# Will this change to a Trainium2 kernel pass its check?

The kernel runs 4 model parts in a row (eva02, gmlpl, whispd, pythia410) on the 8 cores of one Trainium2 chip. It is written with Tile and Bass and kept as a source tree under src/, which a build step joins into one file. The check builds it, runs it in the instruction-level simulator with the race detector on, and compares the outputs with a reference. The source before the change passes.

## The change

~~~diff
--- a/src/eva02/attention.py
+++ b/src/eva02/attention.py
@@ -143,5 +143,4 @@
         self.urge_rows()
         self.run(self.n + 1 - self.round)
         self.env.fill.put(self.s, len(self.env.fill.first), (7, 6, 1, 0))
-        warm(self.env, self.s, self.k, 4)
 
--- a/src/gmlpl/output.py
+++ b/src/gmlpl/output.py
@@ -21,7 +21,7 @@
     return [x, y]
 def own_rows(env, s, p, k, w, x, pair):
     ps = Halves(env.arena, pair, c.OWN, 384)
-    ticks = sum_rows(env, s, k, ps, w.land, w.n, 16, [(k.ones[:, :c.OWN], p.bout), (k.ident[:c.OWN, :c.OWN], x)])
-    s.keep(ticks[-1], w.land, p.bout, k.picks[16][0], k.ident, k.ones)
-    copy_halves(env, s, ps, ticks, w.out)
+    ticks = sum_rows(env, s, k, ps, w.land, w.n, 16, [(k.ones[:, :c.OWN], p.bout), (k.ident[:c.OWN, :c.OWN], x[:c.OWN, :c.D])])
+    s.keep(ticks[-1], w.land, p.bout, k.picks[16][0], k.ident, k.ones, x)
+    return lambda: copy_halves(env, s, ps, ticks, w.out)
 
--- a/src/gmlpl/steps.py
+++ b/src/gmlpl/steps.py
@@ -59,8 +59,7 @@
             s.keep(t, w.part)
 def finish(env, k, p, wave, x, pair):
     with Section(env, f"gmlp_out_{wave}") as s:
-        output.own_rows(env, s, p, k, p.w[wave], x[:c.OWN, :c.D], pair)
-        s.keep(s.now("pe"), x)
+        output.own_rows(env, s, p, k, p.w[wave], x, pair)()
 def store(env, w):
     rows = slice(w.tokens.start, w.tokens.stop)
     env.nc.sync.dma_start(out=env.outs[1][rows, :].rearrange("(i p) d -> i p d", p=128), in_=env.y1[w.tiles[0]:w.tiles[-1] + 1])
--- a/src/pythia410/steps.py
+++ b/src/pythia410/steps.py
@@ -20,11 +20,14 @@
         output.gelu(env, s, p, 3, up)
         attention.place(env, s, p, k, 6, got, [ha, hm])
         prime(env, s, k, Act.Exp)
-def attend(env, k, p):
+def attend(env, k, p, beside):
     with Section(env, "pythia_attend") as s:
         output.down(env, s, p, 0, 0, None)
         x, y = attention.weights(env, s, p, k, (5, 6, 2), None, lambda: output.down(env, s, p, 0, 1, None))
-        output.attention(env, s, p, 0, attention.values(env, s, p, k, (4, 5), x, y))
+        t = attention.values(env, s, p, k, (4, 5), x, y)
+        last = beside(s)
+        output.attention(env, s, p, 0, t)
+        last()
 def finish(env, k, p, idle=0):
     with Section(env, "pythia_out") as s:
         warm(env, s, k, idle)
--- a/src/schedule.py
+++ b/src/schedule.py
@@ -16,6 +16,7 @@
 from src.gmlpl import load as gload
 from src.gmlpl import steps as gmlp
 from src.gmlpl.enter import OwnNorm
+from src.gmlpl.output import own_rows
 from src.gmlpl.pieces import Enter, Pieces as GmlpPieces
 from src.gmlpl.plan import Plan as GmlpPlan
 from src.pythia410 import cache as pcache
@@ -56,10 +57,10 @@
         for part in ea.xn:
             m.gather(part[:], SPREAD, a=16)
     gload.rows(env, g, stream, after=ea.rows[-1])
+    wload.attention_weights(env, w, stream)
     with meet(env, "b", eb.land[:]) as m:
         eva.attend(env, pipe)
         m.scatter(eb.part[:], a=16)
-    wload.attention_weights(env, w, stream, after=eb.land)
     with meet(env, "a", ea.st_all[:]) as m:
         eva.gate_and_sums(env, k, e, 2)
         m.gather(ea.st_rows[:], STATS)
@@ -90,9 +91,8 @@
         m.gather(ga.st_rows[:], STATS)
     wenter.residual_rows(env, w)
     eva.store(env, ea)
-    pload.down(env, q, stream, 0)
+    wload.ffn_weights(env, w, stream)
     wload.output_weights(env, w, stream, "o", after=ga.st_all)
-    wload.ffn_weights(env, w, stream)
     gmlp.project_main(env, k, g, "a")
     eva.collect_hidden(env, k, e, "b")
     down = EvaPieces(env, e, k, eb)
@@ -144,7 +144,8 @@
         pythia.turn_keys(env, k, q, pcache.CHUNKS[3:], (4, 5), (0, 1, 2))
         whisp.finish(env, k, w)
         m.gather(w.y2own[:], whisp.TO_ALL)
-    pload.values(env, q, stream, 0, after=w.y)
+    pload.down(env, q, stream, 0, after=w.y)
+    pload.values(env, q, stream, 0)
     pload.values(env, q, stream, 1)
     eva.finish_rest(env, k, e, 1)
     pcache.tables(env, q)
@@ -155,11 +156,10 @@
         eva.pieces(env, len(env.fill.left))
         m.scatter(gb.part[:], a=16)
         m.gather(eb.out[:], TO_DRAM, a=16)
-        pythia.attend(env, k, q)
-        m.scatter(q.part[:], whisp.TO_OWNERS, a=pc.OWN)
         whisp.store(env, w)
         eva.store(env, eb)
-        gmlp.finish(env, k, g, "b", eb.out, 2)
+        pythia.attend(env, k, q, lambda s: own_rows(env, s, g, k, gb, eb.out, 1))
+        m.scatter(q.part[:], whisp.TO_OWNERS, a=pc.OWN)
         m.gather(gb.out[:], TO_DRAM, a=16)
         pythia.finish(env, k, q)
         m.gather(q.yown[:], whisp.TO_ALL)
~~~

## Review

Nothing has been printed yet beyond the change itself, which reorders weight loads, moves the gMLP output rows of wave b into the Pythia attention section and drops a warm call. This look asks in what order the sections, gathers, scatters and loads stand in the first part of src/schedule.py.

~~~text
$ cat -n src/schedule.py | sed -n '1,80p'
1	from concourse import mybir
2	from concourse.mybir import dt
3	from src.common.constants import Constants
4	from src.common.env import Env
5	from src.common.exchange import SPREAD, STATS, meet
6	from src.common.stream import Stream
7	from src.common.warm import Fill
8	from src.eva02 import config as ec
9	from src.eva02 import load as eload
10	from src.eva02 import steps as eva
11	from src.eva02.attention import Pipeline
12	from src.eva02.ffn import LastSlot, normalize
13	from src.eva02.pieces import Pieces as EvaPieces
14	from src.eva02.plan import Plan as EvaPlan
15	from src.gmlpl import config as gc
16	from src.gmlpl import load as gload
17	from src.gmlpl import steps as gmlp
18	from src.gmlpl.enter import OwnNorm
19	from src.gmlpl.pieces import Enter, Pieces as GmlpPieces
20	from src.gmlpl.plan import Plan as GmlpPlan
21	from src.pythia410 import cache as pcache
22	from src.pythia410 import config as pc
23	from src.pythia410 import load as pload
24	from src.pythia410 import steps as pythia
25	from src.pythia410.plan import Plan as PythiaPlan
26	from src.whispd import config as wc
27	from src.whispd import enter as wenter
28	from src.whispd import load as wload
29	from src.whispd import steps as whisp
30	from src.whispd.plan import Plan as WhispPlan
31	from src.whispd.source import Source
32	ZONES = (("const", 1792), ("front", 43520), ("main", 22528), ("wave_a", 33920), ("wave_b", 44288), ("side", 58496), ("link", 8192))
33	ORDERED = {mybir.EngineType.PE, mybir.EngineType.Activation, mybir.EngineType.DVE, mybir.EngineType.Pool}
34	TO_DRAM = "R (b a) d -> S b (R a) d"
35	def program(env, k, stream, e, g, w, q):
36	    ea, eb, ga, gb = e.w["a"], e.w["b"], g.w["a"], g.w["b"]
37	    pipe = Pipeline(env, e, k, 2)
38	    e.cols2.clear(env)
39	    w.cols.clear(env)
40	    eload.first(env, e, stream)
41	    wload.mask(env, w)
42	    eload.second(env, e, stream)
43	    wload.source(env, w, stream)
44	    eva.project(env, k, e, pipe)
45	    Source(env, w, k, env.fill)
46	    eload.third(env, e, stream)
47	    with meet(env, "a", ea.land[:]) as m:
48	        eva.attend(env, pipe, 4, turn_over=True)
49	        m.scatter(ea.part[:], a=16)
50	    gload.win(env, g, stream, after=ea.land)
51	    eva.columns(env, k, e.cols2, w.cols, warmers=5)
52	    k.select(env)
53	    with meet(env, "a", *[r[:] for r in ea.rows]) as m:
54	        eva.attend(env, pipe, 3)
55	        eva.own_rows(env, k, e, pipe)
56	        for part in ea.xn:
57	            m.gather(part[:], SPREAD, a=16)
58	    gload.rows(env, g, stream, after=ea.rows[-1])
59	    with meet(env, "b", eb.land[:]) as m:
60	        eva.attend(env, pipe)
61	        m.scatter(eb.part[:], a=16)
62	    wload.attention_weights(env, w, stream, after=eb.land)
63	    with meet(env, "a", ea.st_all[:]) as m:
64	        eva.gate_and_sums(env, k, e, 2)
65	        m.gather(ea.st_rows[:], STATS)
66	    eva.low(env, e, "a")
67	    with meet(env, "b", eb.rows[0][:]) as m:
68	        eva.own_norm(env, k, e, "b", 2)
69	        m.gather(eb.xn[0][:], SPREAD, a=16)
70	    eva.pieces(env, 3, (7, 6, 0))
71	    gload.wout(env, g, stream, after=eb.rows[0])
72	    with meet(env, "a", ea.land[:]) as m:
73	        eva.down(env, k, e, "a")
74	        m.scatter(ea.part[:], a=16)
75	    eva.gate_and_seeds(env, k, e, 1)
76	    with meet(env, "a", *[r[:] for r in ga.rows], env.y0[0:2]) as m:
77	        eva.finish(env, k, e, "a", 1, OwnNorm(env, ga))
78	        for part in ga.xn:
79	            m.gather(part[:], SPREAD, a=16)
80	        m.gather(ea.out[:], TO_DRAM, a=16)
~~~

Lines 1 to 80 of src/schedule.py showed the first sections and that wload.attention_weights stands at line 62 with after=eb.land, after the wave b meet of lines 59 to 61. This look asks in what order the loads and sections that the change moves stand in the rest of src/schedule.py.

~~~text
$ cat -n src/schedule.py | sed -n '81,160p'
81	    last = LastSlot(env, e, k, eb, 0)
82	    with meet(env, "b", eb.st_all[:]) as m:
83	        eva.gate(env, k, e, "b", [1], (0, 2))
84	        eva.gate_last(env, last)
85	        gmlp.ahead(env, k, g)
86	        eva.finish_last(env, last)
87	        m.gather(eb.st_rows[:], STATS)
88	    with meet(env, "a", ga.st_all[:]) as m:
89	        gmlp.project_in(env, k, g, "a", main=False)
90	        m.gather(ga.st_rows[:], STATS)
91	    wenter.residual_rows(env, w)
92	    eva.store(env, ea)
93	    pload.down(env, q, stream, 0)
94	    wload.output_weights(env, w, stream, "o", after=ga.st_all)
95	    wload.ffn_weights(env, w, stream)
96	    gmlp.project_main(env, k, g, "a")
97	    eva.collect_hidden(env, k, e, "b")
98	    down = EvaPieces(env, e, k, eb)
99	    down.down(env.fill)
100	    with meet(env, "a", w.land[:, 0, :], ga.land[:], w.xb[:], env.y1[0:2], eb.land[:, 0:2, :], w.mg[:]) as m:
101	        gmlp.mix(env, k, g, lambda s: normalize(env, s, eb, None))
102	        m.scatter(g.part3[:], whisp.TO_OWNERS, a=wc.OWN)
103	        gmlp.partials(env, k, g)
104	        m.scatter(ga.part[:], a=16)
105	        whisp.enter_rows(env, k, w, g.bout, 1)
106	        m.gather(w.y1[:], whisp.TO_ALL)
107	        eva.pieces(env, 2, (7, 5))
108	        gmlp.finish(env, k, g, "a", ea.out, 1)
109	        m.gather(ga.out[:], TO_DRAM, a=16)
110	        pload.keys(env, q, stream, pcache.CHUNKS[:3], after=w.xb)
111	        whisp.self_norm(env, k, w)
112	        m.scatter(eb.part[:, 0:2, :], a=16)
113	        whisp.self_attend(env, k, w)
114	        m.gather(w.mix[:], STATS)
115	    down.rest(env.fill)
116	    enter = Enter(env, g, k, gb)
117	    with meet(env, "a", gb.rows[0][:], w.pays[:]) as m:
118	        norm = OwnNorm(env, gb)
119	        eva.finish(env, k, e, "b", 2, norm)
120	        whisp.cross_enter(env, k, w, lambda s: norm.apply(s, eb.out, None))
121	        m.gather(gb.xn[0][:], SPREAD, a=16)
122	        whisp.cross_attend(env, k, w)
123	        m.scatter(w.pay[:], "R (S a) n -> S a R n", a=wc.OWN)
124	    wload.output_weights(env, w, stream, "co", after=w.mixt)
125	    pload.keys(env, q, stream, pcache.CHUNKS[3:])
126	    pload.attention_weights(env, q, stream, after=w.pays)
127	    pload.down(env, q, stream, 1)
128	    with meet(env, "a", w.xn[:], gb.st_all[:], eb.land[:, 2:3, :]) as m:
129	        whisp.join(env, k, w, enter)
130	        m.gather(w.xn2[:], whisp.TO_ALL)
131	        m.gather(gb.st_rows[:], STATS)
132	        m.scatter(eb.part[:, 2:3, :], a=16)
133	    pload.up(env, q, stream, after=w.xn)
134	    pload.bias_rows(env, q, stream)
135	    gmlp.store(env, ga)
136	    eva.columns(env, k, q.cols)
137	    pythia.turn_keys(env, k, q, pcache.CHUNKS[:3], warmers=3)
138	    pcache.clear(env, q)
139	    with meet(env, "a", w.land[:, 0, :], w.y[:]) as m:
140	        whisp.feed_forward(env, k, w)
141	        m.scatter(w.pd[:], whisp.TO_OWNERS, a=wc.OWN)
142	        whisp.seed_finish(env, k, w)
143	        gmlp.norm_gate(env, k, g, "b")
144	        pythia.turn_keys(env, k, q, pcache.CHUNKS[3:], (4, 5), (0, 1, 2))
145	        whisp.finish(env, k, w)
146	        m.gather(w.y2own[:], whisp.TO_ALL)
147	    pload.values(env, q, stream, 0, after=w.y)
148	    pload.values(env, q, stream, 1)
149	    eva.finish_rest(env, k, e, 1)
150	    pcache.tables(env, q)
151	    GmlpPieces(env, g, k, gb).output(env.fill)
152	    eva.pieces(env, 3)
153	    with meet(env, "a", gb.land[:], env.y0[2:5], q.land[:, 0, :], env.y1[2:4], q.y[:]) as m:
154	        pythia.tokens(env, k, q, w.y)
155	        eva.pieces(env, len(env.fill.left))
156	        m.scatter(gb.part[:], a=16)
157	        m.gather(eb.out[:], TO_DRAM, a=16)
158	        pythia.attend(env, k, q)
159	        m.scatter(q.part[:], whisp.TO_OWNERS, a=pc.OWN)
160	        whisp.store(env, w)
~~~

Lines 81 to 160 of src/schedule.py showed pload.down at line 93 before ga.st_all is awaited at line 94, the final meet from line 153 on, and a pload.values load at line 147 after w.y. This look asks how src/whispd/load.py issues attention_weights, ffn_weights and output_weights.

~~~text
$ cat -n src/whispd/load.py | sed -n '1,70p'
1	from concourse.mybir import AluOpType as Alu
2	from src.whispd import config as c
3	def by_k(env, n):
4	    return env.src("whispd_w_" + n).rearrange("(k p) n -> p k n", p=128)
5	def source(env, p, stream):
6	    s = env.src
7	    stream.load(
8	        [(p.mem, p.mem[:], s("whispd_mem").rearrange("(i p) d -> p i d", p=128))],
9	        [(p.wckv, p.wckv[:, :, i, :], by_k(env, n)) for i, n in enumerate(("ck", "cv"))],
10	        p.cols.loads() + [(p.bv, p.bv[:, i, :], s("whispd_b_" + n).unsqueeze(0)) for i, n in enumerate(("v", "cv"))])
11	def attention_weights(env, p, stream, after=None):
12	    s = env.src
13	    stream.load(
14	        [(p.wqkv, p.wqkv[:, :, i, :], by_k(env, n)) for i, n in enumerate(("k", "q", "v"))],
15	        [(p.wcq, p.wcq[:], by_k(env, "cq"))],
16	        [(p.brow[i], p.brow[i][:], s("whispd_b_" + n).unsqueeze(0)) for i, n in enumerate(("o", "co", "down"))], after=after)
17	def ffn_weights(env, p, stream, after=None):
18	    stream.load([(p.wup, p.wup[:], by_k(env, "up"))], [(p.wdown, p.wdown[:], by_k(env, "down"))], after=after)
19	def output_weights(env, p, stream, name, after=None):
20	    tile = {"o": p.wo, "co": p.wco}[name]
21	    stream.load([(tile, tile[:], by_k(env, name))], after=after)
22	def mask(env, p):
23	    nc = env.nc
24	    nc.gpsimd.memset(p.mask[:], 0.0)
25	    nc.gpsimd.affine_select(out=p.mask[:], in_=p.mask[:], pattern=[[-1, c.T]], compare_op=Alu.is_ge, fill=c.MASK, base=0, channel_multiplier=1)
~~~

Lines 11 to 21 of src/whispd/load.py showed which tiles attention_weights, ffn_weights and output_weights load. This look asks where src/whispd/plan.py places those tiles in the zones.

~~~text
$ cat -n src/whispd/plan.py | sed -n '1,80p'
1	from src.common.arena import F32
2	from src.common.columns import Columns
3	from src.common.norm import NormBuffers
4	from src.whispd import config as c
5	class Plan:
6	    def __init__(self, env, k):
7	        a, s = env.arena, env.src
8	        t = a["side"].take
9	        self.wckv = t("w_wckv", [128, c.KT, 2, c.COLS])
10	        self.wqkv = t("w_wqkv", [128, c.KT, 3, c.COLS])
11	        env.whisp_kept = a["side"].at
12	        self.wcq = t("w_wcq", [128, c.KT, c.COLS])
13	        self.wup = t("w_wup", [128, c.KT, c.FF])
14	        self.wdown = t("w_wdown", [128, c.FK, c.D])
15	        at = a["side"].at
16	        self.ckt = [t(f"w_ckt{g}", [n, c.SRC]) for g, (_, n) in enumerate(c.GROUPS)]
17	        self.cv = t("w_cv", [128, c.ST, c.COLS])
18	        env.whisp_source = at, a["side"].at
19	        self.bv = t("w_bv", [1, 2, c.COLS])
20	        self.brow = [t(f"w_brow{i}", [1, c.D]) for i in range(3)]
21	        self.mask = t("w_mask", [c.T, c.T])
22	        self.pay = t("w_pay", [c.T, c.PAY], F32)
23	        at = a["side"].at
24	        self.pd = t("w_pd", [c.T, c.D])
25	        self.y2own = t("w_y2own", [c.OWN, c.D])
26	        a["side"].rewind(at)
27	        self.hi = t("w_hi", [c.T, c.D])
28	        self.lo = t("w_lo", [c.T, c.D])
29	        at = env.whisp_outputs = a["side"].at
30	        self.mem = t("w_mem", [128, c.ST, c.D])
31	        self.memt = t("w_memt", [128, c.KT, c.SRC])
32	        end = a["side"].at
33	        a["side"].rewind(at)
34	        self.wo = t("w_wo", [128, c.KT, c.D])
35	        self.wco = t("w_wco", [128, c.KT, c.D])
36	        assert a["side"].at == end
37	        self.hid = t("w_hid", [128, c.FK, c.T])
38	        self.land = t("w_land", [c.T, 1, c.D])
39	        vec = [(n, s("whispd_" + n), 128) for n in ("g_a", "b_a", "g_c", "b_c", "g_m", "b_m", "b_up")]
40	        for n in ("b_q", "b_k", "b_cq", "b_ck"):
41	            vec += [(f"{n}{g}", env.ins["whispd_" + n][x:x + m], m) for g, (x, m) in enumerate(c.GROUPS)]
42	        self.cols = Columns(env, a["side"], "w", 7, vec)
43	        self.tokens(env, k)
44	    def tokens(self, env, k):
45	        zone = env.arena["main"]
46	        zone.rewind(env.main_free)
47	        t = zone.take
48	        at = zone.at
49	        self.mix = t("w_mix", [c.HALF, c.COLS])
50	        zone.rewind(at)
51	        self.pays = t("w_pays", [c.OWN, 8, c.PAY], F32)
52	        after = zone.at
53	        zone.rewind(at)
54	        self.x0 = t("w_x0", [c.OWN, c.D])
55	        self.y1 = t("w_y1", [c.OWN, c.D])
56	        zone.rewind(after)
57	        self.xn2 = t("w_xn2", [c.OWN, c.D])
58	        at = zone.at
59	        self.y = t("w_y", [c.T, c.D])
60	        env.whisp_y = at, zone.at
61	        zone.rewind(at)
62	        self.xb = t("w_xb", [c.T, c.D])
63	        self.xn = t("w_xn", [c.T, c.D])
64	        self.ln = [NormBuffers(zone, f"w_ln{i}", n, c.D, k.power) for i, n in enumerate((c.T, c.T, c.OWN))]
65	        self.ht = t("w_ht", [128, c.KT, c.T])
66	        self.q = [t(f"w_q{g}", [n, c.T]) for g, (_, n) in enumerate(c.GROUPS)]
67	        self.kt = [t(f"w_kt{g}", [n, c.T]) for g, (_, n) in enumerate(c.GROUPS)]
68	        self.v = t("w_v", [c.T, c.COLS])
69	        self.neg = t("w_neg", [c.T, c.HEADS], F32)
70	        self.sum = t("w_sum", [c.T, c.HEADS], F32)
71	        self.p = t("w_p", [c.HALF, c.HEADS, c.T])
72	        self.pt = t("w_pt", [c.T, c.HEADS, c.HALF])
73	        self.mixt = t("w_mixt", [128, c.KT, c.T])
74	        self.cmixt = t("w_cmixt", [128, c.KT, c.OWN])
75	        self.oh = t("w_oh", [c.OWN, c.D])
76	        self.ol = t("w_ol", [c.OWN, c.D])
77	        self.fm = t("w_fm", [c.OWN, 4, 24], F32)
78	        zone = env.arena["wave_a"]
79	        t, start = zone.take, env.block_diagonal
80	        zone.rewind(start)
~~~

Lines 7 to 42 of src/whispd/plan.py placed the weights in the side zone. This look asks how src/common/arena.py treats overlapping tiles.

~~~text
$ cat -n src/common/arena.py | sed -n '1,80p'
1	from concourse import mybir
2	BF16, F32, U8 = mybir.dt.bfloat16, mybir.dt.float32, mybir.dt.uint8
3	WIDTH = {BF16: 2, F32: 4, U8: 1}
4	BASE = 16512
5	TOP = 229312
6	HOME = (0, 0, 1, 1, 2, 2, 3, 4)
7	class Zone:
8	    def __init__(self, nc, name, start, end):
9	        self.nc, self.name, self.start, self.end, self.at, self.high = nc, name, start, end, start, start
10	    def take(self, name, shape, dtype=BF16):
11	        size = WIDTH[dtype]
12	        for n in shape[1:]:
13	            size *= n
14	        size = (size + 31) // 32 * 32
15	        assert self.at + size <= self.end, f"zone {self.name}: {name} needs {size} bytes, {self.end - self.at} left"
16	        tensor = self.nc.alloc_sbuf_tensor_at(name, list(shape), dtype, offset=self.at)
17	        self.at += size
18	        self.high = max(self.high, self.at)
19	        return tensor
20	    def rewind(self, to=None):
21	        self.at = self.start if to is None else to
22	class Arena:
23	    def __init__(self, nc, zones):
24	        self.nc = nc
25	        assert nc.sbuf_base <= BASE
26	        self.slab = nc.alloc_sbuf_tensor("arena", [128, TOP - nc.sbuf_base], U8)
27	        at, self.zones = BASE, {}
28	        for name, size in zones:
29	            self.zones[name] = Zone(nc, name, at, at + size)
30	            at += size
31	        assert at <= TOP, f"zones reach {at - TOP} bytes past the end"
32	        self.pairs = [nc.alloc_psum_tensor(f"banks{i}", [128, 1 + (i < 3), 512], F32) for i in range(5)]
33	    def __getitem__(self, name):
34	        return self.zones[name]
35	    def homes(self, banks):
36	        return [self.pairs[i] for i in sorted({HOME[b] for b in banks})]
37	    def bank(self, i, n=512, rows=128):
38	        return self.pairs[HOME[i]][:rows, i % 2 if i < 6 else 0, :n]
39	    def bank16(self, i, n=1024, rows=128):
40	        return self.pairs[HOME[i]][:].bitcast(BF16)[:rows, i % 2 if i < 6 else 0, :n]
41	    def pair(self, i, n=512, rows=128):
42	        return self.pairs[i][:rows, :, :n]
~~~

Lines 10 to 21 of src/common/arena.py showed that a zone hands out SBUF tensors at fixed offsets and that rewind lets later tensors cover earlier bytes; no ordering is set there. This look asks how src/gmlpl/output.py computes the output rows: which banks own_rows and copy_halves use and what they keep alive.

~~~text
$ cat -n src/gmlpl/output.py | sed -n '1,60p'
1	from src.common.own import Halves, copy_halves, sum_rows
2	from src.common.section import wait
3	from src.gmlpl import config as c
4	def partial(env, s, p, w, tokens, rows, pair, out, ready, free=None):
5	    nc, a = env.nc, env.arena
6	    ps = a.pair(pair, c.D // 2, rows)
7	    wait(nc.tensor, free)
8	    for h in range(2):
9	        for m in range(c.CK):
10	            wait(nc.tensor, ready[m] if h == 0 else None)
11	            mm = nc.tensor.matmul(ps[:, h, :], lhsT=w.u[:, m, tokens], rhs=p.wout[:, m, h * 384:(h + 1) * 384], start=m == 0, stop=m == c.CK - 1)
12	        t = s.pe(mm)
13	        if h:
14	            wait(nc.scalar, t)
15	            y = s.act(nc.scalar.copy(out[:, 384:768], ps[:, 1, :]))
16	        else:
17	            wait(nc.vector, t)
18	            x = s.dve(nc.vector.tensor_copy(out[:, 0:384], ps[:, 0, :]))
19	    s.keep([x, y], a.pairs[pair])
20	    s.keep(t, w.u, p.wout)
21	    return [x, y]
22	def own_rows(env, s, p, k, w, x, pair):
23	    ps = Halves(env.arena, pair, c.OWN, 384)
24	    ticks = sum_rows(env, s, k, ps, w.land, w.n, 16, [(k.ones[:, :c.OWN], p.bout), (k.ident[:c.OWN, :c.OWN], x)])
25	    s.keep(ticks[-1], w.land, p.bout, k.picks[16][0], k.ident, k.ones)
26	    copy_halves(env, s, ps, ticks, w.out)
~~~

Lines 22 to 26 of src/gmlpl/output.py showed that own_rows sums into Halves of a bank pair and copies to w.out. The changed schedule uses pair 1 inside pythia.attend. This look asks how sum_rows and copy_halves in src/common/own.py wait and which engine does what.

~~~text
$ cat -n src/common/own.py | sed -n '1,60p'
1	from src.common.section import wait
2	def pick(k, n, b, a=16):
3	    wide, at = k.picks[a]
4	    return wide[:, at - a * b:at - a * b + a * n]
5	class Halves:
6	    def __init__(self, arena, pair, rows, width):
7	        self.home, self.rows, self.width = arena.pairs[pair], rows, width
8	        self.step = 32 if rows <= 32 else 64 if rows <= 64 else 0
9	    def __getitem__(self, h):
10	        return self.home[self.step * h:self.step * h + self.rows, h, :self.width]
11	    def cols(self, h):
12	        return slice(h * self.width, (h + 1) * self.width)
13	def seed_rows(env, s, ps, seeds):
14	    for i, (lhs, rhs) in enumerate(seeds):
15	        for h in range(2):
16	            mm = env.nc.tensor.matmul(ps[h], lhsT=lhs, rhs=rhs[:, ps.cols(h)], start=i == 0, stop=False)
17	    return s.pe(mm)
18	def add_rows(env, s, k, ps, land, n, a):
19	    for b in range(n):
20	        for h in range(2):
21	            mm = env.nc.tensor.matmul(ps[h], lhsT=pick(k, n, b, a), rhs=land[:, b, ps.cols(h)], start=False, stop=b == n - 1)
22	    return [s.pe(mm)] * 2
23	def sum_rows(env, s, k, ps, land, n, a, seeds):
24	    seed_rows(env, s, ps, seeds)
25	    return add_rows(env, s, k, ps, land, n, a)
26	def copy_halves(env, s, ps, ticks, out):
27	    nc = env.nc
28	    wait(nc.vector, ticks[0])
29	    x = s.dve(nc.vector.tensor_copy(out[:, ps.cols(0)], ps[0]))
30	    wait(nc.scalar, ticks[1])
31	    y = s.act(nc.scalar.copy(out[:, ps.cols(1)], ps[1]))
32	    s.keep([x, y], out, ps.home)
~~~

This look asks which banks and engines src/pythia410/output.py uses in down and attention, since pair 1 is now also used inside pythia.attend.

~~~text
$ cat -n src/pythia410/output.py | sed -n '1,60p'
1	from concourse.mybir import ActivationFunctionType as Act
2	from src.common.own import Halves, copy_halves, sum_rows
3	from src.common.section import wait
4	from src.pythia410 import config as c
5	def up(env, s, p, bank, ready, free=None):
6	    nc = env.nc
7	    ps = env.arena.bank(bank, c.FK * c.B).rearrange("p (m b) -> p m b", m=c.FK)
8	    wait(nc.tensor, ready, free)
9	    for m in range(c.FK):
10	        for kt in range(c.KT):
11	            mm = nc.tensor.matmul(ps[:, m, :], lhsT=p.wup[:, kt, m * 128:(m + 1) * 128], rhs=p.hm[:, kt, :], start=kt == 0, stop=kt == c.KT - 1)
12	    t = s.pe(mm)
13	    s.keep(t, p.wup, p.hm)
14	    return t
15	def gelu(env, s, p, bank, ready):
16	    nc = env.nc
17	    ps = env.arena.bank(bank, c.FK * c.B).rearrange("p (m b) -> p m b", m=c.FK)
18	    wait(nc.scalar, ready)
19	    for m in range(c.FK):
20	        u = s.act(nc.scalar.activation(out=p.hid[:, m, :], in_=ps[:, m, :], func=Act.Gelu_apprx_tanh, bias=p.cols("b_up", m)))
21	    s.keep(u, p.hid, p.cols.cols, *env.arena.homes([bank]))
22	def down(env, s, p, pair, h, ready, free=None):
23	    nc = env.nc
24	    ps = env.arena.pair(pair, 512, c.B)
25	    wait(nc.tensor, ready, free)
26	    for m in range(c.FK):
27	        nc.tensor.matmul(ps[:, h, :], lhsT=p.hid[:, m, :], rhs=p.wdown[h][:, m, :], start=m == 0, stop=False)
28	def attention(env, s, p, pair, ready):
29	    nc = env.nc
30	    ps = env.arena.pair(pair, 512, c.B)
31	    wait(nc.tensor, ready)
32	    ticks = [s.pe(nc.tensor.matmul(ps[:, h, :], lhsT=p.mixt[:], rhs=p.wo[:, h * 512:(h + 1) * 512], start=False, stop=True)) for h in range(2)]
33	    wait(nc.vector, ticks[0])
34	    a = s.dve(nc.vector.tensor_copy(p.part[:, 0:512], ps[:, 0, :]))
35	    wait(nc.scalar, ticks[1])
36	    b = s.act(nc.scalar.copy(p.part[:, 512:1024], ps[:, 1, :]))
37	    s.keep(ticks[1], p.hid, *p.wdown, p.mixt, p.wo)
38	    s.keep([a, b], p.part, env.arena.pairs[pair])
39	def finish(env, s, p, k, pair):
40	    ps, ones = Halves(env.arena, pair, c.OWN, 512), k.ones[:, :c.OWN]
41	    ticks = sum_rows(env, s, k, ps, p.land, 1, c.OWN, [(ones, p.brow[0]), (ones, p.brow[1]), (k.own[c.OWN][:], p.x)])
42	    s.keep(ticks[1], p.land, p.x, *p.brow, k.picks[c.OWN][0], k.own[c.OWN], k.ones)
43	    copy_halves(env, s, ps, ticks, p.yown)
~~~

The Pythia attention section now hosts the gMLP output sums on pair 1. Line 6 of src/common/arena.py maps bank 2 to pair 1; attend passes banks (5, 6, 2) to weights, as before the change, and the change passes pair 1 to own_rows. This look asks which engine reads bank 2 in weights and what the PE waits for in values before own_rows.

~~~text
$ cat -n src/pythia410/attention.py | sed -n '1,62p'
1	from concourse.mybir import AluOpType as Alu
2	from concourse.mybir import ActivationFunctionType as Act
3	from src.common.env import AX
4	from src.common.section import wait
5	from src.pythia410 import config as c
6	def place(env, s, p, k, bank, ready, free=None):
7	    nc = env.nc
8	    ps = env.arena.bank16(bank, 3 * c.B).rearrange("p (a b) -> p a b", a=3)
9	    wait(nc.tensor, ready, free)
10	    for i in range(3):
11	        tr = nc.tensor.transpose(ps[:, i, :], p.qkv[:, i, :], k.ident[:c.B, :c.B])
12	    t = s.pe(tr)
13	    flat, step = p.qd[:].rearrange("p b n -> p (b n)"), 2 * c.B + 1
14	    wait(nc.vector, t)
15	    for h in range(2):
16	        rows = slice(64 * h, 64 * h + 64)
17	        s.dve(nc.vector.tensor_copy(flat[rows, h * c.B:h * c.B + (c.B - 1) * step + 1:step], ps[rows, 0, :]))
18	    u = s.dve(nc.vector.tensor_copy(p.kt[:, :, c.PAST], ps[:, 1, :]))
19	    wait(nc.scalar, u)
20	    v = s.act(nc.scalar.copy(p.vt[:], ps[:, 2, :]))
21	    s.keep(t, p.qkv, k.ident)
22	    s.keep(u, p.qd, p.kt)
23	    s.keep(v, p.vt, *env.arena.homes([bank]))
24	def weights(env, s, p, k, banks, ready, beside, free=None):
25	    nc, n = env.nc, 2 * c.B
26	    ps = env.arena.bank(banks[0], c.KEYS, n)
27	    wait(nc.tensor, ready, free)
28	    for b in range(c.B):
29	        mm = nc.tensor.matmul(ps, lhsT=p.qd[:, b, :], rhs=p.kt[:, b, :], start=b == 0, stop=b == c.B - 1)
30	    t = s.pe(mm)
31	    s.keep(t, p.qd, p.kt)
32	    wait(nc.vector, t)
33	    wait(nc.scalar, s.dve(nc.vector.tensor_reduce(out=p.neg[:], in_=ps, axis=AX.X, op=Alu.max, negate=True)))
34	    e = s.act(nc.scalar.activation(out=p.p[:], in_=ps, func=Act.Exp, bias=p.neg[:], accum_out=p.sum[:]))
35	    s.keep(e, p.neg, *env.arena.homes(banks[:1]))
36	    wait(nc.vector, e)
37	    wait(nc.vector, s.dve(nc.vector.reciprocal(p.sum[:], p.sum[:])))
38	    u = s.dve(nc.vector.tensor_scalar(out=p.p[:], in0=p.p[:], scalar1=p.sum[:], scalar2=None, op0=Alu.mult))
39	    beside()
40	    pt, pn = env.arena.bank16(banks[1], n), env.arena.bank16(banks[2], n, 1)
41	    wait(nc.tensor, u)
42	    t0 = s.pe(nc.tensor.transpose(pt, p.p[:, 0:c.PAST], k.ident[:n, :n]))
43	    t1 = s.pe(nc.tensor.transpose(pn, p.p[:, c.PAST:c.KEYS], k.ident[:n, :n]))
44	    wait(nc.vector, t0)
45	    x = s.dve(nc.vector.tensor_copy(p.pt[:], pt))
46	    wait(nc.scalar, t1)
47	    y = s.act(nc.scalar.copy(p.pn[:], pn))
48	    s.keep(t1, p.p, k.ident)
49	    s.keep(x, p.sum, *env.arena.homes(banks[1:2]))
50	    s.keep(y, *env.arena.homes(banks[2:3]))
51	    return x, y
52	def values(env, s, p, k, banks, ready, new_ready):
53	    nc = env.nc
54	    ps = env.arena.bank(banks[0], 2 * c.B).rearrange("p (b h) -> p b h", h=2)
55	    new = env.arena.bank(banks[1], 2 * c.B)
56	    wait(nc.tensor, ready)
57	    for b in range(c.B):
58	        part, at = divmod(b, c.SPLIT[0])
59	        mm = nc.tensor.matmul(ps[:, b, :], lhsT=p.vc[part][:, at, :], rhs=p.pt[:, b::c.B], start=True, stop=True)
60	    wait(nc.tensor, new_ready)
61	    t = s.pe(nc.tensor.matmul(new, lhsT=k.ones[:], rhs=p.pn[:], start=True, stop=True))
62	    wait(nc.vector, t)
~~~

Line 60 of src/pythia410/attention.py makes the PE wait for new_ready, the ACT copy at line 47 that reads bank 2, so pair 1 is free before own_rows on the PE. This look asks which eva02 tiles lie in side, where w_wqkv and w_wcq now land earlier.

~~~text
$ cat -n src/eva02/plan.py | sed -n '1,75p'
1	from src.common.arena import F32
2	from src.common.columns import Columns
3	from src.common.norm import NormBuffers, STATS
4	from src.eva02 import config as c
5	class Plan:
6	    def __init__(self, env, k):
7	        a, s = env.arena, env.src
8	        t = a["front"].take
9	        self.x = [t(f"e_x{i}", [128, c.D]) for i in range(c.SLOTS)]
10	        self.xn = [t(f"e_xn{i}", [128, c.D]) for i in range(c.SLOTS)]
11	        self.ht = t("e_ht", [128, c.KT, c.TOKENS])
12	        self.wk, self.wq, self.wv = (t(f"e_w{n}", [128, c.KT, c.COLS]) for n in "kqv")
13	        self.cs = t("e_cs", [128, 2, c.SLOTS, 32])
14	        self.csx = t("e_csx", [128, 2, c.SLOTS, 128])
15	        self.ga16 = t("e_ga16", [128, 2, c.KT])
16	        self.ga = t("e_ga", [128, 2, c.KT], F32)
17	        self.raw = t("e_rawk", [128, c.TOKENS])
18	        self.ln1 = [NormBuffers(a["front"], f"e_ln1_{i}", 128, c.D, k.power) for i in range(c.SLOTS)]
19	        self.turnsin = [t("e_turnsin0", [128, c.TOKENS])]
20	        a["front"].rewind()
21	        self.wgu = t("e_wgu", [128, c.KT, 2, c.FF])
22	        self.wdown = t("e_wdown", [c.FFW, c.FFK, c.D])
23	        t = a["main"].take
24	        self.brow = [None, t("e_brow1", [1, c.D])]
25	        self.bgu = t("e_bgu", [1, 2, c.FF])
26	        self.silu = [t(f"e_silu{i}", [128, c.FF]) for i in range(2)]
27	        vec = [(n, s("eva02_" + n), 128) for n in ("g_m", "b_m")] + [(n, s("eva02_" + n), c.FFW) for n in ("g_hid", "b_hid")]
28	        self.cols2 = Columns(env, a["main"], "e2", 6, vec)
29	        env.main_free = a["main"].at
30	        self.brow[0] = t("e_brow0", [1, c.D])
31	        self.cos = t("e_cos", [128, c.TOKENS])
32	        self.sin = t("e_sin", [128, c.TOKENS])
33	        self.rot = t("e_rot", [128, 128])
34	        self.turnsin.append(t("e_turnsin1", [128, 384]))
35	        self.bq8 = t("e_bq8", [128, 1], F32)
36	        self.kk = t("e_kk", [128, c.TOKENS])
37	        self.v = t("e_v", [128, c.SLOTS, c.COLS])
38	        self.neg = [t(f"e_neg{i}", [128, 1], F32) for i in range(2)]
39	        self.sum = [t(f"e_sum{i}", [128, 1], F32) for i in range(2)]
40	        self.p = [t(f"e_p{i}", [128, c.TOKENS]) for i in range(2)]
41	        self.pt = [t(f"e_pt{i}", [128, c.TOKENS]) for i in range(2)]
42	        self.wo = t("e_wo", [128, c.D])
43	        self.w = {w: Wave(env, a["wave_" + w], k, w) for w in c.WAVES}
44	        self.cols = Columns(env, a["main"], "e", 6, [(n, s("eva02_" + n), 128) for n in ("b_q", "b_k", "b_v")])
45	class Wave:
46	    def __init__(self, env, zone, k, w):
47	        t, n, own = zone.take, len(c.WAVES[w]), c.own_rows(w)
48	        self.name, self.slots, self.own, self.n = w, c.WAVES[w], own, n
49	        self.land = t(f"e_land_{w}", [128, n, c.D])
50	        parts, width = range(c.PARTS[w]), c.D // c.PARTS[w]
51	        self.rows = [t(f"e_rows{i}_{w}", [128, n, width]) for i in parts]
52	        self.ht = t(f"e_ht2_{w}", [128, c.KT, n * 128])
53	        self.part = t(f"e_part_{w}", [128, n, c.D])
54	        self.raw = t(f"e_raw_{w}", [128, n * 128])
55	        self.q = t(f"e_q_{w}", [128, n * 128])
56	        self.mixt = t(f"e_mixt_{w}", [128, n * 128])
57	        self.xo = t(f"e_xo_{w}", [own, c.D])
58	        self.x1 = t(f"e_x1_{w}", [own, c.D], F32)
59	        self.xn = [t(f"e_xn2{i}_{w}", [own, width]) for i in parts]
60	        self.ln = NormBuffers(zone, f"e_ln2_{w}", own, c.D, k.power)
61	        self.hid = t(f"e_hid_{w}", [128, n, c.FF])
62	        self.hst = t(f"e_hst_{w}", [128, n, STATS], F32)
63	        self.st_rows = t(f"e_str_{w}", [n * STATS, 128], F32)
64	        self.st_all = t(f"e_sta_{w}", [n * STATS, 8, 128], F32)
65	        self.mv = t(f"e_mv_{w}", [128, n, 2], F32)
66	        self.hidt = t(f"e_hidt_{w}", [c.FFW, c.FFK, n * 128])
67	        self.out = env.arena["link"].take(f"e_out_{w}", [own, c.D])
~~~

Lines 7 to 67 of src/eva02/plan.py placed tiles in front, main, wave and link zones, so no eva02 tile named there lies in side. This look asks how src/common/exchange.py orders scatter, gather and landing tiles of a meet.

~~~text
$ grep -rnE . src/common/exchange.py
1:from contextlib import contextmanager
2:from src.common.env import GROUPS
3:SCATTER = "R (S a) b n -> S (R a) b n"
4:SPREAD = "R (b a) n -> S (R a) b n"
5:STATS = "R p f -> S p R f"
6:class Meeting:
7:    def __init__(self, cc, dsts):
8:        self.cc, self.left = cc, list(zip(dsts, cc.sems))
9:    def send(self, src, **word):
10:        dst, sem = self.left.pop(0)
11:        inc = self.cc.remote_dma_broadcast_einops(dst, src, remote_sem=sem, **word)
12:        self.cc.wait_inc(sem, inc, acquire=[dst])
13:    def gather(self, src, pattern, **sizes):
14:        self.send(src, repeat=pattern, sizes=sizes or None)
15:    def scatter(self, src, pattern=SCATTER, **sizes):
16:        self.send(src, rearrange=pattern, sizes=sizes)
17:@contextmanager
18:def meet(env, stream, *dsts):
19:    with env.tc.collective(replica_groups=GROUPS, shared_outs=list(dsts), sems=len(dsts), stream=stream) as cc:
20:        yield Meeting(cc, dsts)
~~~

Lines 8 to 20 of src/common/exchange.py pair each transfer with the next listed destination, an order the change keeps for lines 156 to 165 of src/schedule.py. The lines read show no lost order, though the internals of the Pythia tokens were not opened. The question left is whether the check agrees.

## Verdict

1. The change reorders loads, drops one warm call and moves the wave b own_rows into pythia_attend on pair 1.
2. PSUM, the weightiest risk: bank 2 is half of pair 1 (arena.py line 6), and weights transposes into it (attention.py line 43). Its ACT reader returns y; values makes the PE wait for y (line 60) before own_rows. Attention uses pair 0; copy_halves waits for its ticks and keeps pair 1.
3. Blocking: the PE now meets gb.land before the q.part scatter. The gb.part scatter stands ahead, at line 156 of schedule.py, so no cycle appears. Destinations keep their order (line 153), which Meeting.send pops.
4. Earlier w_wqkv, w_wcq, w_brow, w_wup and w_wdown: whispd/plan.py takes these bytes first, and eva02/plan.py takes none in side. The later load of p.wdown[0] precedes attend.

Forecast: passes.

## The check

~~~text
tile_stack_eva02_gmlpl_whispd_pythia410.py: 50 modules, 2727 lines
Relative error of output 0 in the simulator: 5.331e-03
Relative error of output 1 in the simulator: 6.434e-03
Relative error of output 2 in the simulator: 7.832e-03
Relative error of output 3 in the simulator: 8.294e-03
1 passed
~~~

## What the pass rests on

The check passed with four relative errors below 1e-2, so the moved rows are ordered on these runs. The order judged weightiest is that values, with its PE wait for y at line 60 of src/pythia410/attention.py, comes before own_rows. Does calling beside before values let the PE write bank 2 while the ACT copy reads it?

In pythia_attend the transpose into pn uses bank 2, which is half 0 of pair 1, and an ACT copy into p.pn reads it and marks y. The PE waits for y inside values, at line 60 of src/pythia410/attention.py, and own_rows comes after that, so its first matmul into pair 1 finds the bank read. With own_rows called before values, the p.pn matmul keeps its wait, but the seed matmul of own_rows overwrites bank 2 with nothing that orders it after the ACT read, since Tile adds no waits between instructions of one section.

~~~diff
--- a/src/pythia410/steps.py
+++ b/src/pythia410/steps.py
@@ -24,8 +24,8 @@
     with Section(env, "pythia_attend") as s:
         output.down(env, s, p, 0, 0, None)
         x, y = attention.weights(env, s, p, k, (5, 6, 2), None, lambda: output.down(env, s, p, 0, 1, None))
+        last = beside(s)
         t = attention.values(env, s, p, k, (4, 5), x, y)
-        last = beside(s)
         output.attention(env, s, p, 0, t)
         last()
 def finish(env, k, p, idle=0):
~~~

Data race: the race detector likely reports RaceCondition between the PE seed matmul of seed_rows into banks1 and the ACT copy of pn into p.pn, at line 47 of src/pythia410/attention.py.

~~~text
tile_stack_eva02_gmlpl_whispd_pythia410.py: 50 modules, 2727 lines
E   concourse.bass_interp.WorkerRaceCondition: Worker process crashed during simulation: 1 (exit code 1), 2 (exit code 1), 3 (exit code 1), 4 (exit code 1), 5 (exit code 1), 6 (exit code 1), 7 (exit code 1), 8 (exit code 1)
E   Worker 1 raised bass_rust.PsumBankConflict: PSUM bank conflict (core 0): Activation READ(banks1) and the earlier PE WRITE(banks1) both use PSUM bank 2, partitions 0-31, and nothing orders them: the earlier instruction is PE instruction #1226 and engine Activation is only synchronized with PE instructions through #1225. Two engines may not access one 2048-byte PSUM bank within the same 32-partition quadrant at the same time, reads included and whether or not their bytes overlap (here partitions 0-31 on PE and 0-0 on Activation): the bank is one single-ported RAM per partition and the hardware does not arbitrate. On trn2 the NEFF runs to completion and NRT reports TRAINIUM_NC_ERROR_TYPE_PSUM_COLLISION (NRT_EXEC_COMPLETED_WITH_ERR, code 1004), a colliding read can return corrupted data and a colliding Activation or DVE write is mostly dropped; measured for every pairing of a PE write, an Activation read or write and a DVE read or write in one block, clean across quadrants and across banks. Order the two with a semaphore wait, or put them on different banks. (neuron-cc's scheduler fe
E   Prior Instruction I-3387 :  PE Matmult out=[dt.float32@banks1_set:[[1024, 32], [1, 384]]] in=[dt.bfloat16@timed_kernel/g_bout_225_set:[[768, 1], [1, 384]], dt.bfloat16@timed_kernel/ones_row_99_set:[[128, 1], [1, 32]]] start_tensor_calc=True stop_tensor_calc=False tile_size=(32, 32) tile_position=(0, 0)  layer=timed_kernel
E   Current Instruction I-3386 : ACT TensorCopy wait:S[line_pe]>=248 out=[dt.bfloat16@timed_kernel/p_pn_359_set:[[96, 1], [1, 96]]] in=[dt.bfloat16@banks1_set:[[2048, 1], [1, 96]]]  update:S[line_act]++1 layer=timed_kernel
E   Prior WRITE AP: PhysicalAccessPattern(ap=[[1024, 32], [1, 384]], offset=0, dtype=dt.float32, dynamic_ap_info=None, memref='banks1', memsetref='banks1_set', shape_register=None, bass_ap=None)
E   Current READ AP: PhysicalAccessPattern(ap=[[2048, 1], [1, 96]], offset=0, dtype=dt.bfloat16, dynamic_ap_info=None, memref='banks1', memsetref='banks1_set', shape_register=None, bass_ap=None)
E   Prior Instruction Traceback:
E     File "test_sim_stack_eva02_gmlpl_whispd_pythia410.py", line 1161, in test_tile_stack_eva02_gmlpl_whispd_pythia410
E       _rtest()
E     File "test_sim_stack_eva02_gmlpl_whispd_pythia410.py", line 867, in test_tile_stack_eva02_gmlpl_whispd_pythia410
E       _ret = tile_stack_eva02_gmlpl_whispd_pythia410_kernel(tc, ins, outs)
E     File "src/main.py:9, in tile_stack_eva02_gmlpl_whispd_pythia410_kernel
E       schedule__run(tc, ins, outs)
E     File "src/schedule.py:180, in schedule__run
E       schedule__program(env, k, stream, e, g, w, q)
E     File "src/schedule.py:161, in schedule__program
E       pythia410_steps__attend(env, k, q, lambda s: gmlpl_output__own_rows(env, s, g, k, gb, eb.out, 1))
E     File "src/pythia410/steps.py:27, in pythia410_steps__attend
E       last = beside(s)
E     File "src/schedule.py:161, in <lambda>
E       pythia410_steps__attend(env, k, q, lambda s: gmlpl_output__own_rows(env, s, g, k, gb, eb.out, 1))
E     File "src/gmlpl/output.py:24, in gmlpl_output__own_rows
E       ticks = common_own__sum_rows(env, s, k, ps, w.land, w.n, 16, [(k.ones[:, :gmlpl_config__OWN], p.bout), (k.ident[:gmlpl_config__OWN, :gmlpl_config__OWN], x[:gmlpl_config__OWN, :gmlpl_config__D])])
E     File "src/common/own.py:24, in common_own__sum_rows
E       common_own__seed_rows(env, s, ps, seeds)
E     File "src/common/own.py:16, in common_own__seed_rows
E       mm = env.nc.tensor.matmul(ps[h], lhsT=lhs, rhs=rhs[:, ps.cols(h)], start=i == 0, stop=False)
E   Current Instruction Traceback:
E     File "test_sim_stack_eva02_gmlpl_whispd_pythia410.py", line 1161, in test_tile_stack_eva02_gmlpl_whispd_pythia410
E       _rtest()
E     File "test_sim_stack_eva02_gmlpl_whispd_pythia410.py", line 867, in test_tile_stack_eva02_gmlpl_whispd_pythia410
E       _ret = tile_stack_eva02_gmlpl_whispd_pythia410_kernel(tc, ins, outs)
E     File "src/main.py:9, in tile_stack_eva02_gmlpl_whispd_pythia410_kernel
E       schedule__run(tc, ins, outs)
E     File "src/schedule.py:180, in schedule__run
E       schedule__program(env, k, stream, e, g, w, q)
E     File "src/schedule.py:161, in schedule__program
E       pythia410_steps__attend(env, k, q, lambda s: gmlpl_output__own_rows(env, s, g, k, gb, eb.out, 1))
E     File "src/pythia410/steps.py:26, in pythia410_steps__attend
E       x, y = pythia410_attention__weights(env, s, p, k, (5, 6, 2), None, lambda: pythia410_output__down(env, s, p, 0, 1, None))
E     File "src/pythia410/attention.py:47, in pythia410_attention__weights
E       y = s.act(nc.scalar.copy(p.pn[:], pn))
E   (The other workers' errors are in this exception's `raised`, and on stderr.)
1 failed
~~~

## Why

In pythia_attend, weights in src/pythia410/attention.py transposes into bank 2, half of PSUM pair 1, and the ACT copy of pn at line 47 marks y. In values the PE waits for y at line 60; in the changed kernel, which passed, own_rows on pair 1 follows. Calling beside before values, with nothing else changed, ended in a conflict between the seed matmul and that copy. The swap moved own_rows ahead of all of values, so it does not isolate that wait; nor does it test the load moves or the dropped warm call.

The try's forecast slipped on the error: it named RaceCondition, but worker 1 raised PsumBankConflict, on bank 2 of banks1.

The kernel failed where own_rows wrote bank 2 with its matmuls traced between the ACT copy and the PE's wait for y, and passed where none stood there.

Read before the verdict: src/schedule.py:1-80, src/schedule.py:81-160, src/whispd/load.py:1-70, src/whispd/plan.py:1-80, src/common/arena.py:1-80, src/gmlpl/output.py:1-60, src/common/own.py:1-60, src/pythia410/output.py:1-60, src/pythia410/attention.py:1-62, src/eva02/plan.py:1-75.
